# Will this change to a Trainium2 kernel pass its check?

The kernel runs 3 model parts in a row (pythia, phi, minicpm) on the 8 cores of one Trainium2 chip. It is written with Tile and Bass and kept as a source tree under src/, which a build step joins into one file. The check builds it, runs it in the instruction-level simulator with the race detector on, and compares the outputs with a reference. The source before the change passes.

## The change

~~~diff
--- a/src/common/exchange.py
+++ b/src/common/exchange.py
@@ -3,6 +3,7 @@
 from src.common.base import BF16, CORES, D, ENG, GROUPS, P
 from src.common.order import free_of
 from src.common.routes import arms
+STEPS = (1, 3, 13, 14, 15)
 class Flow:
     def __init__(self, slot):
         self.slot = slot
@@ -44,6 +45,13 @@
     def gather(self, flow, there, here, word, **sizes):
         self._broadcast(flow, there, here, repeat=word, sizes=sizes)
     def arrive(self, flow, *buffers):
+        self.nn = getattr(self, 'nn', 0) + 1
+        print('ARRIVE', self.nn, flow.broadcast, [b.tensor.name for b in buffers])
+        if self.nn in STEPS and flow.broadcast == 16:
+            for _ in range(7):
+                self.cc.wait_inc(flow.slot, 2, block_collective=True)
+            self.cc.wait_inc(flow.slot, 2, acquire=list(buffers), block_collective=True)
+            return
         self.cc.wait_inc(flow.slot, flow.broadcast, acquire=list(buffers))
     def reader(self, inst):
         return free_of(self.tc, inst, self.triggers, "the arrivals cover the data")
~~~

## Review

The diff splits one wait of 16 in arrive of src/common/exchange.py into seven executed waits of 2 and one acquiring wait of 2, for chosen step numbers. Around this hunk, what does Flow hold, and who triggers increments on flow.slot?

~~~text
$ cat -n src/common/exchange.py | sed -n '1,70p'
1	from contextlib import contextmanager
2	from concourse import bass
3	from src.common.base import BF16, CORES, D, ENG, GROUPS, P
4	from src.common.order import free_of
5	from src.common.routes import arms
6	class Flow:
7	    def __init__(self, slot):
8	        self.slot = slot
9	        self.broadcast = 0
10	        self.pieces = 0
11	class Exchange:
12	    def __init__(self, tc, arena):
13	        self.tc, self.nc, self.arena, self.cc, self.ranks, self.triggers = tc, tc.nc, arena, None, {}, []
14	    def open(self, shared, flows, counted=1, own_barrier=False):
15	        self.collective = self.tc.collective(
16	            replica_groups=GROUPS, shared_outs=shared, sems=flows + counted, alternate_barrier_sems=own_barrier
17	        )
18	        self.cc = self.collective.__enter__()
19	        self.slots = list(self.cc.sems)
20	        self.spare = [self.slots.pop() for _ in range(counted)]
21	        self.sent = self.spare.pop() if counted else None
22	        self.triggers, self.sources, self.told, self.counted = [], [], 0, 0
23	    def close(self):
24	        assert not self.slots, "flows of the block that nothing uses"
25	        for view in self.sources:
26	            self.arena.check_view(view)
27	        self.collective.__exit__(None, None, None)
28	    @contextmanager
29	    def block(self, shared, flows, **kind):
30	        self.open(shared, flows, **kind)
31	        yield self
32	        self.close()
33	    def flow(self):
34	        return Flow(self.slots.pop(0))
35	    def _broadcast(self, flow, there, here, **word):
36	        flow.broadcast += self.cc.remote_dma_broadcast_einops(
37	            there, here, remote_sem=flow.slot, local_sem=self.sent, **word
38	        )
39	        self.triggers.append(self.cc.last_trigger)
40	        self.sources.append(here)
41	        self.counted += 1
42	    def scatter(self, flow, there, here, word, **sizes):
43	        self._broadcast(flow, there, here, rearrange=word, sizes=sizes)
44	    def gather(self, flow, there, here, word, **sizes):
45	        self._broadcast(flow, there, here, repeat=word, sizes=sizes)
46	    def arrive(self, flow, *buffers):
47	        self.cc.wait_inc(flow.slot, flow.broadcast, acquire=list(buffers))
48	    def reader(self, inst):
49	        return free_of(self.tc, inst, self.triggers, "the arrivals cover the data")
50	    def _send(self, flow, there, here, arm, target):
51	        self.cc.remote_dma(
52	            there, here, remote_sem=flow.slot, local_sem=self.sent, pid=arm.chip[target].pnc,
53	            routing_id=arm.chip[target].rid, dma_engine_mask=arm.mask(arm.rank, target),
54	        )
55	    def swap(self, flow, there, here, shared):
56	        for arm in arms(self.tc, ENG.Pool):
57	            other = arm.rank ^ 1
58	            self._send(flow, there(arm.rank), here(arm.rank), arm, other)
59	            self.cc.wait_inc(flow.slot, arm.engines(other, arm.rank), acquire=[shared])
60	    def to_root(self, sends, arrived=(), last=False):
61	        self.sources += [here for _, pieces in sends for _, here in pieces(0)]
62	        for arm in arms(self.tc, ENG.Pool):
63	            for flow, pieces in sends if arm.rank else ():
64	                for there, here in pieces(arm.rank):
65	                    self._send(flow, there, here, arm, 0)
66	            if arm.rank == 0:
67	                for flow, buffers in arrived:
68	                    pieces = flow.pieces + sum(len(to(0)) for of, to in sends if of is flow)
69	                    self.cc.wait_inc(flow.slot, pieces * arm.arrivals(), acquire=buffers)
70	            if last:
~~~

Lines 35-47 show that flow.broadcast sums the returned broadcast counts and that one wait acquires all buffers; lines 12-13 do not show an nn attribute. Where in the libraries are wait_inc and its block_collective flag defined?

~~~text
$ grep -rnE 'def wait_inc|block_collective|def remote_dma_broadcast_einops|class .*Collective' lib/concourse
(library or docs, not printed)
~~~

The definitions stand in lib/concourse/tile.py: class at line 603, wait_inc at 727, with block_collective handled near lines 771 to 806. How does an executing wait differ from a plain one in Pool order and count, and does it consume 2 as an added target?

~~~text
$ cat -n lib/concourse/tile.py | sed -n '727,806p'
(library or docs, not printed)
~~~

The docstring in lib/concourse/tile.py lines 745-773 says that an executing wait stands on Pool and holds the collective's later sends, with deadlock if such a later send belongs to the counted set, or if a peer cannot make its counted send until it has that later send. Three hazards open: partial waits of 2 that different peers can meet, a Pool or send-order block, an acquire that covers only 2. Which code in the rest of src/common/exchange.py sends, waits or orders on these flows?

~~~text
$ cat -n src/common/exchange.py | sed -n '70,135p'
70	            if last:
71	                told = self.told + sum(len(to(0)) for _, to in sends)
72	                self._settle(told * arm.engines(arm.rank, 0) if arm.rank else 0)
73	        for flow, pieces in sends:
74	            flow.pieces += len(pieces(0))
75	            self.told += len(pieces(0))
76	    def all_to_root(self, flow, pieces, masks, arrived):
77	        self.sources += [here for _, here in pieces(0)]
78	        union = 0
79	        for mask in masks:
80	            union |= mask
81	        for arm in arms(self.tc, ENG.Pool):
82	            root = arm.chip[0]
83	            transfers = [
84	                bass.RemoteDMATransfer(
85	                    dma_engine_mask=mask, srcs=[bass.Src(here)],
86	                    dsts=[bass.Dst(there, rid=root.rid, pnc=root.pnc, write_sem=flow.slot.sem)],
87	                )
88	                for mask, (there, here) in zip(masks, pieces(arm.rank))
89	            ]
90	            self.cc.remote_dma_fused(transfers, local_sem=self.sent)
91	            if arm.rank == 0:
92	                self.cc.wait_inc(flow.slot, CORES * sum(mask.bit_count() for mask in masks), acquire=[arrived])
93	            self._settle((self.told * arm.engines(arm.rank, 0) if arm.rank else 0) + union.bit_count())
94	    def settle_broadcasts(self):
95	        assert not self.told
96	        count = self.counted * self.nc.gpsimd.remote_dma_broadcast_local_sem_inc
97	        self.cc.wait_inc(self.sent, count, acquire_for_writing=self.sources)
98	        self.sent, self.sources, self.counted = self.spare.pop(), [], 0
99	    def _settle(self, told):
100	        count = self.counted * self.nc.gpsimd.remote_dma_broadcast_local_sem_inc + told
101	        self.cc.wait_inc(self.sent, count, acquire_for_writing=self.sources, block_collective=True)
102	    def rank(self, queue):
103	        if queue not in self.ranks:
104	            self.ranks[queue] = queue.partition_id()
105	        return self.ranks[queue]
106	    def store(self, queue, out, here):
107	        queue.dma_start(out=out, in_=here, cond=self.rank(queue) == 0)
108	def all_to_all(k, there, here, word, **sizes):
109	    flow = k.xch.flow()
110	    k.xch.scatter(flow, there, here, word, **sizes)
111	    k.xch.arrive(flow, there)
112	def all_gather(k, whole, parts, word):
113	    flow = k.xch.flow()
114	    for there, here in parts:
115	        k.xch.gather(flow, there, here, word)
116	    k.xch.arrive(flow, whole)
117	def hand_on(k, flow, x, mine):
118	    k.xch.gather(flow, x.rearrange("p (r f) -> p r f", r=CORES), mine, "R p f -> S p R f")
119	    k.xch.arrive(flow, x)
120	class Rows:
121	    def __init__(self, whole):
122	        self.whole = whole
123	        self.slots = whole.rearrange("p (r f) -> p r f", r=CORES)
124	    def store(self, xch, queue, out):
125	        xch.store(queue, out, self.whole)
126	class GatheredRows(Rows):
127	    def __init__(self, k, tiles, n):
128	        super().__init__(k.nc.dram_tensor(f"{k.NAME}_rows{n}", [P, D], BF16)[:, :])
129	        self.tiles, self.n = tiles, n
130	    @property
131	    def mine(self):
132	        return self.tiles[self.n][:]
133	    def pieces(self, a, b):
134	        return lambda rank: [(self.slots[:, rank, a:b], self.mine[:, a:b])]
135	    def keep(self, queue, there=None, here=None):
~~~

Lines 108-119 show all_to_all and hand_on sending and then arriving on one flow; lines 99-101 show _settle already blocking Pool on self.sent. Still open is whether a partial wait of 2 out of 16 is ambiguous: what do docs state on semaphore races, partial counts and remote_wait_inc?

~~~text
$ grep -rnE '[Ss]emaphore race|SemaphoreRace|semaphore_race|remote_wait_inc|partial (count|wait)|several waits|which (of the )?increments?|in any order|sum of the waits' docs
(nothing)
~~~

That search of docs/ showed nothing on semaphore races, so the partial count is not settled. Which library lines implement remote_wait_inc on collective semaphores and the race check of a wait that several increments can meet?

~~~text
$ grep -rnE 'def remote_wait_inc|[Ss]emaphore race|class \w*Race\w*|def _?check_\w*(sem|wait)\w*|ambiguous|different increments|could be satisfied|not ordered with' lib/concourse
(library or docs, not printed)
~~~

The results pointed to lib/concourse/race_detector.pyi, SemaphoreRace at line 42 and RaceDetector at 112, and to remote_wait_inc in bass_core_rust.pyi line 350. What rule makes a semaphore wait a race in race_detector.pyi, and does it concern counts that only part of the increments reach?

~~~text
$ cat -n lib/concourse/race_detector.pyi | sed -n '1,75p'
(library or docs, not printed)
~~~

Lines 41-42 of race_detector.pyi only name SemaphoreRace and give no rule. The class RaceDetector stands at line 112, found by the grep before. Do its methods and comments state how a wait that several senders' increments can satisfy is judged?

~~~text
$ cat -n lib/concourse/race_detector.pyi | sed -n '112,191p'
(library or docs, not printed)
~~~

Those lines state no rule on partial waits. The earlier grep put remote_wait_inc at bass_core_rust.pyi line 350. Does its text say whether incs add up, what an early partial wait proves, and what the detector accepts?

~~~text
$ cat -n lib/concourse/bass_core_rust.pyi | sed -n '284,362p'
(library or docs, not printed)
~~~

Lines 284-360 of bass_core_rust.pyi carry signatures without a rule, so the partial counts of exchange.py line 47's replacement stay unjudged. The definition list also named check_wait in bass_interp_rust.pyi. Which library lines speak of waits below the total, of order among increments, or raise SemaphoreRace?

~~~text
$ grep -rnE 'SemaphoreRace|check_wait|[Pp]artial (count|arriv|wait|sum|total)|increments? (that|which|from|may|can|could|in)|racing increment|unordered increment|below the total|prefix of the arrivals' lib/concourse
(library or docs, not printed)
~~~

No library line read states the partial-wait rule; that hazard stays open. The other side is the order of sends and arrivals: lines 108-119 define all_to_all, all_gather and hand_on. Which src lines call these or arrive directly, in which order, and does any send stand after its own arrival on the same flow?

~~~text
$ grep -rnE '\.arrive\(|all_to_all\(|all_gather\(|hand_on\(|\.flow\(\)|xch\.block\(|xch\.open\(|\.scatter\(|\.gather\(|settle_broadcasts\(' src
src/pythia/down.py:63:    scatter(k, k.xch.flow(), received(k, i), k.part[i % 2])
src/pythia/down.py:67:        k.xch.settle_broadcasts()
src/pythia/down.py:74:    rows, flow = k.rows_of[i], k.xch.flow()
src/pythia/down.py:76:        hand_on(k, flow, rows.whole, mine(k, i))
src/pythia/down.py:87:    k.xch.open(shared, 2 * NT, counted=NT, own_barrier=True)
src/pythia/attention.py:53:    with k.xch.block([k.mixR[:]], 1, counted=0, own_barrier=True) as xch:
src/pythia/attention.py:55:        xch.swap(xch.flow(), there, here, k.mixR[:])
src/common/partials.py:5:    k.xch.scatter(flow, recv[tokens], flat(partial)[tokens], "R p S n -> S p R n")
src/common/partials.py:6:    k.xch.arrive(flow, recv[tokens])
src/common/exchange.py:94:    def settle_broadcasts(self):
src/common/exchange.py:108:def all_to_all(k, there, here, word, **sizes):
src/common/exchange.py:109:    flow = k.xch.flow()
src/common/exchange.py:110:    k.xch.scatter(flow, there, here, word, **sizes)
src/common/exchange.py:111:    k.xch.arrive(flow, there)
src/common/exchange.py:112:def all_gather(k, whole, parts, word):
src/common/exchange.py:113:    flow = k.xch.flow()
src/common/exchange.py:115:        k.xch.gather(flow, there, here, word)
src/common/exchange.py:116:    k.xch.arrive(flow, whole)
src/common/exchange.py:117:def hand_on(k, flow, x, mine):
src/common/exchange.py:118:    k.xch.gather(flow, x.rearrange("p (r f) -> p r f", r=CORES), mine, "R p f -> S p R f")
src/common/exchange.py:119:    k.xch.arrive(flow, x)
src/phi/down.py:20:    scatter(k, k.xch.flow(), k.recv[:], k.partial[tt], tokens)
src/phi/down.py:32:    k.xch.settle_broadcasts()
src/phi/layer.py:63:    k.xch.open(arrivals, 3 + TT + 1 + k.heir.FLOWS, counted=2)
src/phi/out.py:16:    k.root = [k.xch.flow() for _ in range(TT)]
src/phi/out.py:20:    hand_on(k, k.xch.flow(), k.heir.x[:], xs)
src/minicpm/mix.py:22:    all_gather(k, k.mrecv[:], [(k.mrecv[:], k.mixrow[0::8, :])], "R p f -> S (R p) f")
src/minicpm/mix.py:53:    all_gather(k, flat(k.x2t[:]), [(flat(k.x2t[:]), flat(k.x2s[0::2]))], "R p f -> S (R p) f")
src/minicpm/front.py:64:    all_to_all(k, there[:], here[:], "R (S i) f -> S (R i) f", i=BL)
src/minicpm/ffn.py:70:    all_to_all(k, k.precv[:], k.psend[:], "R p S f -> S p R f")
src/minicpm/ffn.py:77:    k.xch.all_to_root(k.xch.flow(), pieces, OUT_ENGINES, k.orow[:])
~~~

The src list shows each arrive line printed after its own scatter or gather (exchange.py 110-111, 113-116, 118-119; partials.py 5-6), so no self-held send appears there. The first lib search placed the class at tile.py 603, with its mention of executed waits for everything sent at 655. What does that class text say about partial counts on a slot?

~~~text
$ cat -n lib/concourse/tile.py | sed -n '603,682p'
(library or docs, not printed)
~~~

The class text in lib/concourse/tile.py gives no explicit rule for partial counts. Of local_sem= completion slots it does say, at 653-654, that no further send may use the slot after a wait_inc which Pool does not execute, because that send could be done earlier and complete the count; at 655 it asks for an executed wait on all that the slot's sends add, ahead of the next REBASE. The partial-wait hazard therefore remains open and weighs most. Does the run report the waits of 2 as a race on the flow semaphore, or accept them?

## Verdict

1. The change replaces, at chosen arrivals whose flow.broadcast is 16, one non-executing wait of 16 by seven executed waits of 2 and an eighth acquiring wait of 2.
2. Before, exchange.py 47 announced the whole sum from 36-38, so the wait was met after the complete set had landed.
3. Sum: 7 times 2 plus 2 is 16. If announcements add up, as the text "will gain inc" at tile.py 737 suggests, the last wait still covers the buffers. Data race and wrong values are therefore unlikely; the lowering was not read.
4. Blocking: tile.py 745-749 and 770-773 make an executed wait hold this collective's later sends, and the group deadlock if one of them belongs to the counted set or if a peer cannot make its counted send without it. exchange.py 110-111, 113-116, 118-119 and partials.py 5-6 send before they arrive. No cycle is visible there; Pool order after scheduling was not read, so that stays open at low weight.
5. Partial counts: the broadcast's senders share flow.slot, and nothing read orders their increments. The waits at 2, 4 and up to 14 can likely be met by different peers' increments. tile.py 653-654 warns of something related, but for a completion slot whose wait Pool does not execute and on which a later send is made. No detector rule was read, since race_detector.pyi 41-42 only names SemaphoreRace, so this is open.
6. It weighs most: the detector likely rejects an executed wait which interchangeable increments can meet, giving a semaphore race.

Forecast: semaphore race.

## The check

~~~text
tile_stack_pythia_phi_minicpm_b.py: 48 modules, 2657 lines
E   concourse.bass_interp.WorkerRaceCondition: Worker process crashed during simulation: 4 (exit code 1), 5 (exit code 1), 7 (exit code 1)
E   Worker 4 raised bass_rust.SemaphoreRace: Pool (I-3913) waits for semaphore $116 collective_1_88 >= 2, which can be met by core 3 (I-3908) (incremented it to 2) and also by core 7 (I-3908) (incremented it to 10): on hardware the wait may pass after either.
E   (The other workers' errors are in this exception's `raised`, and on stderr.)
1 failed
~~~

## Finding the cause

The run answered the question: worker 4 rejects the wait of at least 2 on collective_1_88, met by core 3's or core 7's increment of I-3908. What do the other workers raise?

~~~text
$ grep -rnE 'ARRIVE|SemaphoreRace|Worker [0-9]|RaceCondition' check.log
32:Worker 5 failed:
45:bass_rust.SemaphoreRace: Pool (I-3913) waits for semaphore $116 collective_1_88 >= 2, which can be met by core 4 (I-3908) (incremented it to 2) and also by core 3 (I-3908) (incremented it to 10): on hardware the wait may pass after either.
46:Worker 7 failed:
59:bass_rust.SemaphoreRace: Pool (I-3913) waits for semaphore $116 collective_1_88 >= 2, which can be met by core 6 (I-3908) (incremented it to 2) and also by core 3 (I-3908) (incremented it to 10): on hardware the wait may pass after either.
60:Worker 4 failed:
73:bass_rust.SemaphoreRace: Pool (I-3913) waits for semaphore $116 collective_1_88 >= 2, which can be met by core 3 (I-3908) (incremented it to 2) and also by core 7 (I-3908) (incremented it to 10): on hardware the wait may pass after either.
87:E   concourse.bass_interp.WorkerRaceCondition: Worker process crashed during simulation: 4 (exit code 1), 5 (exit code 1), 7 (exit code 1)
88:E   Worker 4 raised bass_rust.SemaphoreRace: Pool (I-3913) waits for semaphore $116 collective_1_88 >= 2, which can be met by core 3 (I-3908) (incremented it to 2) and also by core 7 (I-3908) (incremented it to 10): on hardware the wait may pass after either.
~~~

Workers 4, 5 and 7 raise on I-3913. One executed full wait would hold this collective's later sends. In src/pythia/down.py, do the sends precede their waits?

~~~text
$ cat -n src/pythia/down.py | sed -n '48,107p'
48	                full += 1
49	                done[hands.full, full] = [free[n]]
50	        for rank in pe_arms(k.nc):
51	            if owns_rest(rank, i):
52	                products(k.mixR[:, tokens], k.wo[2][:])
53	        for inst in products(*steps[-1], stop=True):
54	            inst.then_inc(hands.full, 1)
55	        for n, (acc, c) in enumerate(chunks):
56	            k.act.wait_ge(hands.full, full + n + 1)
57	            k.copy("a", part[:, :, c, :], acc[:]).then_inc(hands.free, 1)
58	        done[hands.full, full + len(chunks)] = [k.wo[2], k.wdn[len(DOWN) - 1], k.mixT, k.mixR, *k.hid]
59	        done[hands.free, len(chunks)] = [*(acc for acc, _ in chunks), part]
60	def received(k, i):
61	    return k.recv[i % 2][:]
62	def send(k, i, settle=True):
63	    scatter(k, k.xch.flow(), received(k, i), k.part[i % 2])
64	    if i >= HANDED:
65	        hold(k.tc, k.xch.triggers[-1].ins, k.heir.seen[i % 2], "the buffer is free everywhere")
66	    if settle:
67	        k.xch.settle_broadcasts()
68	def mine(k, i):
69	    return k.mine[i][:] if i < HANDED else k.rows_of[i].mine
70	def sum_tile(k, i):
71	    add_up = split_sum if i < HANDED else pair_sum
72	    add_up(k, mine(k, i), received(k, i), k.two[:], k.xcols[:, i], k.bias[:])
73	def leave(k, i, **last):
74	    rows, flow = k.rows_of[i], k.xch.flow()
75	    if i < HANDED:
76	        hand_on(k, flow, rows.whole, mine(k, i))
77	        store(k, i)
78	    else:
79	        rows.keep(k.pool)
80	        k.xch.to_root([(flow, rows.pieces(0, OWN))], [(flow, [rows.whole])], **last)
81	def store(k, i):
82	    k.rows_of[i].store(k.xch, k.sp, k.out[i * P : (i + 1) * P, :])
83	def down(k):
84	    project(k, 0)
85	    k.rows_of = [*(Rows(x[:]) for x in k.heir.x), *(GatheredRows(k, k.own, n) for n in range(NT - HANDED))]
86	    shared = [recv[:] for recv in k.recv] + [rows.whole for rows in k.rows_of]
87	    k.xch.open(shared, 2 * NT, counted=NT, own_barrier=True)
88	    bias_sum(k, k.bias[:], k.bias16[:])
89	    send(k, 0)
90	    sum_tile(k, 0)
91	    leave(k, 0)
92	    send(k, 1)
93	def second(k):
94	    sum_tile(k, 1)
95	    leave(k, 1)
96	def third(k):
97	    project(k, 1)
98	    send(k, 2)
99	def fifth(k):
100	    project_last(k)
101	    send(k, 3, settle=False)
102	def sixth(k):
103	    sum_tile(k, 2)
104	    leave(k, 2)
105	def end(k):
106	    sum_tile(k, 3)
107	    leave(k, 3, last=True)
~~~

The earlier list of callers names src/minicpm/front.py line 64 with an all_to_all. Does that function send before it waits, and does anything in it rely on Pool between the send and the arrival?

~~~text
$ cat -n src/minicpm/front.py | sed -n '40,80p'
40	    for t in tiles:
41	        n, at = Q.find(t)
42	        for h in range(HL):
43	            col, end = QW * at + HQ * h, k.wq[n].shape[1]
44	            window = k.wq[n][:, col : min(col + P, end)]
45	            out = k.whole("queries")[0 : window.shape[1], B * h : B * h + B]
46	            k.mm(out, window, k.xt[:, t, :], start=t == 0 and h == 0)
47	def queries_to_sbuf(k):
48	    heads = lambda ap: ap.rearrange("p (h b) -> p h b", b=B)
49	    q = k.whole("queries")[0:HQ, 0 : HL * B]
50	    k.mul("v", heads(k.qt[:]), heads(q), k.rat[:].unsqueeze(1).to_broadcast([HQ, HL, B]))
51	def absorb_w_uk(k):
52	    dst = k.qsend[:, 0 : HL * ROW].rearrange("b (h c) -> b h c", c=ROW)
53	    where = [(0, 0), (0, 1), (0, 2), (1, 0), (1, 1)]
54	    outs = [k.whole("absorbed", bank)[GROUPS[g], 0:C] for bank, g in where]
55	    rope = k.whole("rope")[0:B, 0 : HL * ROT].rearrange("b (h r) -> b h r", r=ROT)
56	    for h in range(HL):
57	        k.mm(outs[h], k.qt[0:HE, B * h : B * h + B], k.wukt[:, h].rearrange("e n c -> e (n c)"), start=True)
58	    for h in range(HL):
59	        k.mm(rope[:, h, :], k.qt[64:96, B * h : B * h + B], k.rope[64:96, :], start=h == 0)
60	    for h, (bank, _) in enumerate(where):
61	        k.copy("va"[bank], dst[:, h, 0:C], outs[h])
62	    k.queries_ready = k.copy("a", dst[:, :, C:ROW], rope)
63	def _to_sequences(k, there, here):
64	    all_to_all(k, there[:], here[:], "R (S i) f -> S (R i) f", i=BL)
65	def send_new_latent(k):
66	    _to_sequences(k, k.kvrecv, k.kvsend)
67	def send_queries(k):
68	    _to_sequences(k, k.qrecv, k.qsend)
69	def second_cache(k):
70	    k.stream.run("minicpm_second_cache", loads.second_cache(k), row=SHORT)
71	def gate(k):
72	    k.stream.run("minicpm_gate", loads.gate_up(k, range(GATED)), arrived(k, k.x, k.probe[:]), row=SHORT)
73	def main(k):
74	    k.stream.run("minicpm_main", loads.gate_up(k, range(GATED, len(GATE_UP))), k.queries_ready, row=SHORT)
75	def ready(k):
76	    fills(k)
77	    rope_constants(k)
78	    transpose_w_uk(k)
79	    new_latent_constants(k)
80	    late_constants(k)
~~~

The reads show that src/pythia/down.py line 63 hands a fresh flow to scatter and front.py line 64 calls all_to_all, both sending before arriving; Pool work between send and wait was not shown by those lines. The cause is settled by the message. Does one executed wait for the full count cure it?

SemaphoreRace names I-3913 on Pool: it waits for collective_1_88 >= 2, which core 3 meets by incrementing to 2, and which core 7 could also meet, though it incremented to 10; both did so in I-3908. The broadcast of exchange.py 35-38 returns 16 as flow.broadcast, and the increments of different cores land on one flow.slot with nothing ordering them. The change's loop of seven executed wait_inc(flow.slot, 2, block_collective=True) makes Pool stop at a partial count, so which core lets the first wait pass is not determined. Before the change one wait of flow.broadcast covered the complete set.

~~~diff
--- a/src/common/exchange.py
+++ b/src/common/exchange.py
@@ -48,9 +48,7 @@
         self.nn = getattr(self, 'nn', 0) + 1
         print('ARRIVE', self.nn, flow.broadcast, [b.tensor.name for b in buffers])
         if self.nn in STEPS and flow.broadcast == 16:
-            for _ in range(7):
-                self.cc.wait_inc(flow.slot, 2, block_collective=True)
-            self.cc.wait_inc(flow.slot, 2, acquire=list(buffers), block_collective=True)
+            self.cc.wait_inc(flow.slot, flow.broadcast, acquire=list(buffers), block_collective=True)
             return
         self.cc.wait_inc(flow.slot, flow.broadcast, acquire=list(buffers))
     def reader(self, inst):
~~~

The check likely passes: the executed Pool wait now asks for all 16 increments, so each sender is needed and no alternative increment can meet it. The remaining risk is a deadlock if a later send on Pool is needed by a peer first, which the lines read do not suggest.

~~~text
tile_stack_pythia_phi_minicpm_b.py: 48 modules, 2655 lines
Relative error of output 0 in the simulator: 3.905e-03
Relative error of output 1 in the simulator: 5.740e-03
Relative error of output 2 in the simulator: 7.356e-03
1 passed
~~~

## Why

In src/common/exchange.py the changed arrive split one wait of flow.broadcast, 16, into eight executed waits of 2 on the same flow.slot, at the arrivals that STEPS selects. Worker 4 raised SemaphoreRace: Pool (I-3913) waited for collective_1_88 >= 2, which core 3's increment to 2 or core 7's increment to 10 could meet; workers 5 and 7 raised the same for other pairs of cores. With one wait of flow.broadcast, still with block_collective=True, the check passed, so executing the wait was not by itself the fault. The messages name only the threshold 2; the runs do not isolate the later thresholds or the single steps.

In these runs, a broadcast's arrivals counted on one slot in executed waits of 2 failed, while one wait for flow.broadcast held, executed or not.

Read before the verdict: src/common/exchange.py:1-70, lib/concourse/tile.py:727-806, src/common/exchange.py:70-135, lib/concourse/race_detector.pyi:1-75, lib/concourse/race_detector.pyi:112-191, lib/concourse/bass_core_rust.pyi:284-362, lib/concourse/tile.py:603-682.
